# Will this change to a Trainium2 kernel pass its check?

The kernel runs 3 model parts in a row (glmedge, zamba, falcon3) on the 8 cores of one Trainium2 chip. It is written with Tile and Bass and kept as a source tree under src/, which a build step joins into one file. The check builds it, runs it in the instruction-level simulator with the race detector on, and compares the outputs with a reference. The source before the change passes.

## The change

~~~diff
--- a/src/common/sems.py
+++ b/src/common/sems.py
@@ -1,7 +1,7 @@
 from types import SimpleNamespace
 from src.common import exchange, stream
 NAMES = """
-    const_dve const_pool early angles small steps vec_pe vec_dve x0 x1 x2
+    const_dve const_pool early angles small steps wk wv vec_pe vec_dve x0 x1 x2
     prep_pe prep_dve tab_dve tab_pe tab_act own_act own_pool stat_act norm_act norm_pe bc_act
     qkv_pe qkv_act qkv_dve perm_pe v_act
     att_pe att_max att_act att_dve att_tp att_pt att_pv att_mix
--- a/src/falcon3/plan.py
+++ b/src/falcon3/plan.py
@@ -12,5 +12,5 @@
     ("part", "weights", S5 + 3264, [128, 256], BF16), ("fsum", "keys", 4096, [128, 2, 512], F32), ("fy", "keys", 8192, [128, 16, 2, 16], BF16),
 ]
 K, V, Q, WK, WV, O = (8, 9), (3, 2), (10, 0), 11, 1, (8, 9)
-FULL_K, FULL_V, FULL_Q, FULL_WK, FULL_WV, FULL_O = (32, 64), (96, 96), (64, 96), 32, 96, (64, 96)
+FULL_K, FULL_V, FULL_Q, FULL_WK, FULL_WV, FULL_O = (32, 64), (96, 96), (64, 64), 32, 96, (64, 96)
 
--- a/src/glmedge/loads.py
+++ b/src/glmedge/loads.py
@@ -1,12 +1,16 @@
 from src.common import exchange, stream
-from src.glmedge import plan
+from src.glmedge import plan, prep
 def _w(k, name):
     return k.ins["glmedge_" + name]
 def first(k):
     to = stream.view(k, plan.WKV, 2, 16, 128)
-    kv = (plan.WKV, None, [(to[:, i], _w(k, n).rearrange("(p k) c -> p k c", k=16)) for i, n in enumerate(("w_k", "w_v"))])
+    kv = [(to[:, i], _w(k, n).rearrange("(p k) c -> p k c", k=16)) for i, n in enumerate(("w_k", "w_v"))]
+    k.sp.dma_start(out=kv[0][0], in_=kv[0][1]).then_inc(k.s.wk, 16)
     to, of = stream.view(k, plan.WQ, 16, 256), _w(k, "w_q").rearrange("(p k) c -> p k c", k=16)
-    return [kv, (plan.WQ, None, [(to[:, a:a + 8, :], of[:, a:a + 8, :]) for a in (0, 8)])]
+    stream.emit(k, [(plan.WQ, None, [(to[:, a:a + 8, :], of[:, a:a + 8, :]) for a in (0, 8)])])
+    prep.fetch(k, 1)
+    k.sp.dma_start(out=kv[1][0], in_=kv[1][1]).then_inc(k.s.wv, 16)
+    prep.fetch(k, 2)
 def _columns(k, first, half, free=(None, None)):
     to, out = stream.area(k, first, 3, 2, 16, 384), []
     for i, name in enumerate(("w_gate", "w_up")):
--- a/src/glmedge/plan.py
+++ b/src/glmedge/plan.py
@@ -13,5 +13,5 @@
     ("sq", "scratch", 11776, [128, 2, 2, 128], BF16),
 ]
 WKV, WQ, WO, WGU, WD = 0, 1, 2, (3, 6), (9, 10, 0)
-FULL_WD = (32, 32, 64)
+FULL_WD = (32, 32, 32)
 
--- a/src/glmedge/prep.py
+++ b/src/glmedge/prep.py
@@ -13,14 +13,14 @@
     k.dve.wait_ge(s.angles, 32)
     for to, of in ((t.cosd, t.cosn), (t.sind, t.sinn)):
         k.dve.tensor_copy(to[:, :, 0:64].rearrange("p b (i two) -> p b i two", two=2), of[:].unsqueeze(3).to_broadcast([128, 3, 32, 2])).then_inc(s.tab_dve, 1)
-def transpose(k, b):
+def transpose(k, b, span=range(4)):
     t, s = k.t, k.s
     chunks = t.x[:, b, :].rearrange("p (q k) -> p q k", k=16)
     if b == 0:
         k.pe.wait_ge(s.const_dve, consts.IDENT)
         k.dve.wait_ge(s.tab_dve, 1)
     k.pe.wait_ge((s.x0, s.x1, s.x2)[b], 16)
-    for g in range(4):
+    for g in span:
         n, half = 4 * b + g, k.bank[g % 2][:].bitcast(BF16)
         if n >= 2:
             k.pe.wait_ge(s.prep_dve, n - 1)
@@ -37,11 +37,12 @@
     k.act.wait_ge(k.s.stat_act, b + 1)
     k.act.wait_ge(k.s.const_dve, consts.IDENT)
     norm.root(k, slice(b, b + 1), 2048, k.t.eps6, 2 * b)
-def scale_tables(k):
+def scale_tables(k, b):
     k.dve.wait_ge(k.s.tab_act, 2)
-    k.dve.wait_ge(k.s.bc_act, 3)
+    k.dve.wait_ge(k.s.bc_act, b + 1)
     for table in (k.t.cosT, k.t.sinT):
-        k.dve.tensor_tensor(out=table[:], in0=table[:], in1=k.t.bc[:, 0:3, :].rearrange("p b t -> p (b t)"), op=OP.mult).then_inc(k.s.tab_dve, 1)
+        part = table[:, b * 128:(b + 1) * 128]
+        k.dve.tensor_tensor(out=part, in0=part, in1=k.t.bc[:, b, :], op=OP.mult).then_inc(k.s.tab_dve, 1)
 def warm(k, n):
     k.pe.wait_ge(k.s.const_dve, 1)
     for _ in range(n):
--- a/src/glmedge/qkv.py
+++ b/src/glmedge/qkv.py
@@ -7,7 +7,7 @@
     x, out = t.xg[:, :, b * 128:(b + 1) * 128], ps[:, i * 128:(i + 1) * 128]
     if i == 0:
         if b == 0:
-            k.pe.wait_ge(s.full[plan.WKV], 32)
+            k.pe.wait_ge(s.wk, 16)
         elif b == 2:
             k.pe.wait_ge(s.v_act, 1)
         k.pe.wait_ge(s.prep_dve, 4 * b + 4)
@@ -17,6 +17,8 @@
         w = kv[:, 0] if i == 0 else q[:, :, i * 128 - 128:i * 128]
         matmul.run(k, out, [(w[:, c, :], x[:, c, :]) for c in range(16)])
         return
+    if b == 0:
+        k.pe.wait_ge(s.wv, 16)
     matmul.run(k, out, [(x[:, c, :], kv[:, 1, c, :]) for c in range(16)]).then_inc(s.qkv_pe, 1)
     k.act.wait_ge(s.qkv_pe, b + 1)
     if b == 2:
@@ -32,7 +34,7 @@
     k.pe.wait_ge(s.qkv_dve, 3 * b)
     k.pe.matmul(ps[:, 0:384], t.perm[:], t.raw[:, b % 2].rearrange("p i t -> p (i t)"), start=True, stop=True).then_inc(s.perm_pe, 1)
     k.dve.wait_ge(s.qkv_act, b + 1)
-    k.dve.wait_ge(s.tab_dve, 5)
+    k.dve.wait_ge(s.tab_dve, 5 + 2 * b)
     k.dve.wait_ge(s.qkv_dve, 3 * b)
     k.dve.tensor_tensor(out=t.ra[:], in0=t.raw[:, b % 2], in1=table(t.cosT), op=OP.mult).then_inc(s.qkv_dve, 1)
     k.dve.wait_ge(s.perm_pe, b + 1)
--- a/src/schedule.py
+++ b/src/schedule.py
@@ -12,40 +12,47 @@
 FRONT, REAR = (0, 1), (2, 3)
 def start(k):
     vectors.gain(k)
-    for b in range(3):
-        prep.fetch(k, b)
+    prep.fetch(k, 0)
     vectors.angles(k)
-    stream.emit(k, loads.first(k))
+    loads.first(k)
     vectors.load(k)
     for layer_loads in (loads.early, vectors.steps, loads.late, zloads.early, floads.keys, zloads.last, floads.loads, floads.last):
         stream.emit(k, layer_loads(k))
     k.act.preload_act_table_set(norm.TABLE)
     consts.emit(k)
     prep.gain(k)
+def rotary(k, b):
+    norm.spread(k, b, 5, 2 * b + 2)
+    prep.scale_tables(k, b)
+    qkv.rotate(k, b)
 def glmedge(k):
     prep.warm(k, 24)
-    for b in range(3):
-        prep.transpose(k, b)
-        prep.statistics(k, b)
+    prep.transpose(k, 0)
+    prep.statistics(k, 0)
+    prep.warm(k, 16)
+    qkv.project(k, 0, 0)
     prep.double(k)
     prep.turn_tables(k)
-    norm.spread(k, 0, 5, 6, 3)
-    prep.scale_tables(k)
-    prep.warm(k, 40)
-    for i in range(4):
-        qkv.project(k, 0, i)
+    qkv.project(k, 0, 1)
+    qkv.project(k, 0, 2)
+    prep.transpose(k, 1)
+    qkv.project(k, 0, 3)
     qkv.values(k, 0)
+    prep.statistics(k, 1)
     qkv.project(k, 1, 0)
-    qkv.rotate(k, 0)
+    rotary(k, 0)
+    prep.transpose(k, 2, FRONT)
     qkv.project(k, 1, 1)
+    prep.transpose(k, 2, REAR)
     qkv.project(k, 1, 2)
     attention.scores(k, 0)
     attention.exponents(k, 0)
     attention.divide(k, 0)
     qkv.project(k, 1, 3)
     qkv.values(k, 1)
+    prep.statistics(k, 2)
     qkv.project(k, 2, 0)
-    qkv.rotate(k, 1)
+    rotary(k, 1)
     attention.transpose(k, 0)
     qkv.project(k, 2, 1)
     attention.mix(k, 0)
@@ -56,7 +63,7 @@
     qkv.project(k, 2, 3)
     qkv.values(k, 2)
     attention.transpose(k, 1)
-    qkv.rotate(k, 2)
+    rotary(k, 2)
     attention.mix(k, 1)
     prep.own(k)
     attention.scores(k, 2)
~~~

## Review

The diff splits the scaling of the rotary tables by batch and reorders src/schedule.py. Which waits and counts do transpose, statistics, turn_tables, double and scale_tables in src/glmedge/prep.py use today?

~~~text
$ cat -n src/glmedge/prep.py | sed -n '1,80p'
1	from src.common import consts, norm, vectors
2	from src.common.types import AF, BF16, OP
3	from src.glmedge import plan
4	def fetch(k, b):
5	    sem = (k.s.x0, k.s.x1, k.s.x2)[b]
6	    k.sp.dma_start(out=k.t.x[:, b, :], in_=k.ins["glmedge_x"][b * 128:(b + 1) * 128, :]).then_inc(sem, 16)
7	def gain(k):
8	    t, s = k.t, k.s
9	    k.dve.wait_ge(s.early, 16)
10	    k.dve.tensor_copy(t.gainf[:], t.gain[:]).then_inc(s.tab_dve, 1)
11	def double(k):
12	    t, s = k.t, k.s
13	    k.dve.wait_ge(s.angles, 32)
14	    for to, of in ((t.cosd, t.cosn), (t.sind, t.sinn)):
15	        k.dve.tensor_copy(to[:, :, 0:64].rearrange("p b (i two) -> p b i two", two=2), of[:].unsqueeze(3).to_broadcast([128, 3, 32, 2])).then_inc(s.tab_dve, 1)
16	def transpose(k, b):
17	    t, s = k.t, k.s
18	    chunks = t.x[:, b, :].rearrange("p (q k) -> p q k", k=16)
19	    if b == 0:
20	        k.pe.wait_ge(s.const_dve, consts.IDENT)
21	        k.dve.wait_ge(s.tab_dve, 1)
22	    k.pe.wait_ge((s.x0, s.x1, s.x2)[b], 16)
23	    for g in range(4):
24	        n, half = 4 * b + g, k.bank[g % 2][:].bitcast(BF16)
25	        if n >= 2:
26	            k.pe.wait_ge(s.prep_dve, n - 1)
27	        for i in range(4):
28	            last = k.pe.transpose(half[:, i * 128:(i + 1) * 128], chunks[:, :, 4 * g + i], t.ident[:])
29	        last.then_inc(s.prep_pe, 1)
30	        k.dve.wait_ge(s.prep_pe, n + 1)
31	        k.dve.tensor_tensor(out=t.xg[:, 4 * g:4 * g + 4, b * 128:(b + 1) * 128], in0=half[:, 0:512].rearrange("p (i t) -> p i t", i=4),
32	                            in1=t.gainf[:, 4 * g:4 * g + 4].unsqueeze(2).to_broadcast([128, 4, 128]), op=OP.mult).then_inc(s.prep_dve, 1)
33	def statistics(k, b):
34	    k.act.wait_ge((k.s.x0, k.s.x1, k.s.x2)[b], 16)
35	    k.act.wait_ge(k.s.stat_act, b)
36	    k.act.activation(k.t.junk[:], k.t.x[:, b, :], AF.Square, accum_out=k.t.ss[:, b:b + 1]).then_inc(k.s.stat_act, 1)
37	    k.act.wait_ge(k.s.stat_act, b + 1)
38	    k.act.wait_ge(k.s.const_dve, consts.IDENT)
39	    norm.root(k, slice(b, b + 1), 2048, k.t.eps6, 2 * b)
40	def scale_tables(k):
41	    k.dve.wait_ge(k.s.tab_act, 2)
42	    k.dve.wait_ge(k.s.bc_act, 3)
43	    for table in (k.t.cosT, k.t.sinT):
44	        k.dve.tensor_tensor(out=table[:], in0=table[:], in1=k.t.bc[:, 0:3, :].rearrange("p b t -> p (b t)"), op=OP.mult).then_inc(k.s.tab_dve, 1)
45	def warm(k, n):
46	    k.pe.wait_ge(k.s.const_dve, 1)
47	    for _ in range(n):
48	        k.pe.matmul(k.bank[7][:, 0:128], k.t.ones[:], k.t.ones[:], start=True, stop=True)
49	def turn_tables(k):
50	    t, s = k.t, k.s
51	    k.pe.wait_ge(s.tab_dve, 3)
52	    for i, (bank, of, to) in enumerate(((4, t.cosd, t.cosT), (6, t.sind, t.sinT))):
53	        half = k.bank[bank][:].bitcast(BF16)
54	        for b in range(3):
55	            last = k.pe.transpose(half[:, b * 128:(b + 1) * 128], of[:, b, :], t.ident[:])
56	        last.then_inc(s.tab_pe, 1)
57	        k.act.wait_ge(s.tab_pe, i + 1)
58	        k.act.copy(to[:], half[:, 0:384]).then_inc(s.tab_act, 1)
59	def own(k):
60	    t, s, half = k.t, k.s, k.bank[5][:].bitcast(BF16)
61	    k.pe.wait_ge(s.small, vectors.SMALL)
62	    for m in range(2):
63	        for b in range(3):
64	            k.pe.transpose(half[:, m * 384 + b * 128:m * 384 + (b + 1) * 128], t.xown[:, b, m * 128:(m + 1) * 128], t.ident[:])
65	    vectors.turn(k, half[:, 768:800])
66	    k.act.wait_ge(s.vec_pe, 1)
67	    k.act.copy(t.vec[:], half[:, 768:800]).then_inc(s.own_act, 1)
68	    k.act.copy(t.xT[:], half[:, 0:768].rearrange("p (m t) -> p m t", m=2)).then_inc(s.own_act, 1)
69	    k.pool.wait_ge(s.own_act, 2)
70	    for m in range(2):
71	        k.pool.tensor_scalar(out=t.xTg[:, m, :], in0=t.xT[:, m, :], scalar1=t.vec[:, vectors.GM + m:vectors.GM + m + 1], scalar2=None, op0=OP.mult).then_inc(s.own_pool, 1)
~~~

src/glmedge/prep.py shows transpose in banks 0 and 1, turn_tables in 4 and 6, warm in 7, and norm.root called with 2*b. The diff calls norm.spread(k, b, 5, 2*b+2) per batch; which bank, norm_act threshold and bc_act counts does src/common/norm.py give?

~~~text
$ cat -n src/common/norm.py | sed -n '1,60p'
1	from src.common.types import AF, F32
2	TABLE = "natural_log_exp_and_others"
3	PLAN = [
4	    ("ss", "state", 13824, [128, 12], F32), ("rs", "state", 13888, [128, 12], F32), ("eight", "state", 13952, [128, 8], F32),
5	    ("bc", "state", 9216, [128, 6, 128], F32),
6	]
7	def gathered(k, n, parts, width, eps):
8	    k.act.wait_ge(k.s.norm_act, 3 * n - 3)
9	    k.act.activation(k.t.eight[:], parts, AF.Copy, accum_out=k.t.ss[:, n:n + 1]).then_inc(k.s.norm_act, 1)
10	    root(k, slice(n, n + 1), width, eps, 3 * n - 2)
11	def root(k, cols, width, eps, before):
12	    t, s = k.t, k.s
13	    k.act.wait_ge(s.norm_act, before)
14	    k.act.activation(t.rs[:, cols], t.ss[:, cols], AF.Ln, bias=eps[:], scale=1.0 / width).then_inc(s.norm_act, 1)
15	    k.act.wait_ge(s.norm_act, before + 1)
16	    k.act.activation(t.rs[:, cols], t.rs[:, cols], AF.Exp, scale=-0.5).then_inc(s.norm_act, 1)
17	def spread(k, n, bank, ready, count=1, first=0):
18	    t, s, ps = k.t, k.s, k.bank[bank][:, first:first + 128 * count]
19	    k.pe.wait_ge(s.norm_act, ready)
20	    k.pe.wait_ge(s.bc_act, n)
21	    for i in range(count):
22	        last = k.pe.matmul(ps[:, i * 128:(i + 1) * 128], t.rs[:, n + i:n + i + 1].to_broadcast([128, 128]), t.identf[:], start=True, stop=True)
23	    last.then_inc(s.norm_pe, count)
24	    k.act.wait_ge(s.norm_pe, n + count)
25	    k.act.copy(t.bc[:, n % 6:n % 6 + count, :], ps.rearrange("p (i t) -> p i t", i=count)).then_inc(s.bc_act, count)
26	def partial(k, squares, out, last=True):
27	    blocks = squares.shape[1]
28	    for m in range(blocks):
29	        ins = k.pe.matmul(out, squares[:, m, :], k.t.ones[:, 0:1], start=m == 0, stop=m == blocks - 1)
30	    if last:
31	        ins.then_inc(k.s.ss_pe, 1)
32	def attach(k, count, ps, message):
33	    k.dve.wait_ge(k.s.ss_pe, count)
34	    k.dve.tensor_copy(message.bitcast(F32), ps).then_inc(k.s.ss_dve, 1)
~~~

The qkv.py hunks of the diff change waits: which PSUM banks do project, values and rotate in src/glmedge/qkv.py use, and which waits guard them?

~~~text
$ cat -n src/glmedge/qkv.py | sed -n '1,60p'
1	from src.common import consts, matmul, stream
2	from src.common.types import AF, OP
3	from src.glmedge import plan
4	def project(k, b, i):
5	    t, s, ps = k.t, k.s, k.bank[2 + b % 2]
6	    kv, q = stream.view(k, plan.WKV, 2, 16, 128), stream.view(k, plan.WQ, 16, 256)
7	    x, out = t.xg[:, :, b * 128:(b + 1) * 128], ps[:, i * 128:(i + 1) * 128]
8	    if i == 0:
9	        if b == 0:
10	            k.pe.wait_ge(s.full[plan.WKV], 32)
11	        elif b == 2:
12	            k.pe.wait_ge(s.v_act, 1)
13	        k.pe.wait_ge(s.prep_dve, 4 * b + 4)
14	    elif (i, b) == (1, 0):
15	        k.pe.wait_ge(s.full[plan.WQ], 32)
16	    if i < 3:
17	        w = kv[:, 0] if i == 0 else q[:, :, i * 128 - 128:i * 128]
18	        matmul.run(k, out, [(w[:, c, :], x[:, c, :]) for c in range(16)])
19	        return
20	    matmul.run(k, out, [(x[:, c, :], kv[:, 1, c, :]) for c in range(16)]).then_inc(s.qkv_pe, 1)
21	    k.act.wait_ge(s.qkv_pe, b + 1)
22	    if b == 2:
23	        k.act.wait_ge(s.qkv_dve, 3)
24	    k.act.copy(t.raw[:, b % 2], ps[:, 0:384].rearrange("p (i t) -> p i t", i=3)).then_inc(s.qkv_act, 1)
25	def rotate(k, b):
26	    t, s, ps = k.t, k.s, k.bank[4]
27	    three, cols = [128, 3, 128], slice(b * 128, (b + 1) * 128)
28	    table = lambda a: a[:, cols].unsqueeze(1).to_broadcast(three)
29	    k.pe.wait_ge(s.const_dve, consts.PERM)
30	    k.pe.wait_ge(s.tab_act, 2)
31	    k.pe.wait_ge(s.qkv_act, b + 1)
32	    k.pe.wait_ge(s.qkv_dve, 3 * b)
33	    k.pe.matmul(ps[:, 0:384], t.perm[:], t.raw[:, b % 2].rearrange("p i t -> p (i t)"), start=True, stop=True).then_inc(s.perm_pe, 1)
34	    k.dve.wait_ge(s.qkv_act, b + 1)
35	    k.dve.wait_ge(s.tab_dve, 5)
36	    k.dve.wait_ge(s.qkv_dve, 3 * b)
37	    k.dve.tensor_tensor(out=t.ra[:], in0=t.raw[:, b % 2], in1=table(t.cosT), op=OP.mult).then_inc(s.qkv_dve, 1)
38	    k.dve.wait_ge(s.perm_pe, b + 1)
39	    k.dve.tensor_tensor(out=t.rb[:], in0=ps[:, 0:384].rearrange("p (i t) -> p i t", i=3), in1=table(t.sinT), op=OP.mult).then_inc(s.qkv_dve, 1)
40	    k.dve.wait_ge(s.qkv_dve, 3 * b + 2)
41	    k.dve.tensor_tensor(out=t.rot[:, :, cols], in0=t.ra[:], in1=t.rb[:], op=OP.add).then_inc(s.qkv_dve, 1)
42	def values(k, b):
43	    k.act.wait_ge(k.s.norm_act, 2 * b + 2)
44	    k.act.activation(k.t.v[:, b, :], k.bank[2 + b % 2][:, 384:512], AF.Copy, scale=k.t.rs[:, b:b + 1]).then_inc(k.s.v_act, 1)
~~~

norm.spread has PE wait for norm_act and for bc_act n, which the earlier spreads' ACT copies increment. Hazards: bank 5 against attention, junk, x, cosT and gainf outliving their old lifetime, tab_dve counts, weight slots. Where does src/glmedge/plan.py place these tiles?

~~~text
$ cat -n src/glmedge/plan.py | sed -n '1,20p'
1	from src.common.types import BF16, F32
2	SCALE = 0.088388348
3	PLAN = [
4	    ("x", "gather", 12384, [128, 3, 2048], BF16), ("xg", "gather", 24768, [128, 16, 384], BF16),
5	    ("xT", "state", 0, [128, 2, 384], BF16), ("xTg", "state", 1536, [128, 2, 384], F32), ("x1", "state", 4608, [128, 2, 384], F32),
6	    ("x2", "state", 7680, [128, 2, 384], BF16), ("hid", "message", 12928, [128, 6, 384], BF16),
7	    ("p", "keys", 0, [128, 6, 384], BF16), ("pT", "keys", 4608, [128, 2, 3, 384], BF16), ("junk", "keys", 9216, [128, 2048], BF16),
8	    ("cosd", "keys", 13312, [128, 3, 128], BF16), ("sind", "keys", 14080, [128, 3, 128], BF16), ("stat", "keys", 14848, [128, 4, 6], F32),
9	    ("cosT", "scratch", 0, [128, 384], F32), ("sinT", "scratch", 1536, [128, 384], F32), ("raw", "scratch", 3072, [128, 2, 3, 128], BF16),
10	    ("ra", "scratch", 5632, [128, 3, 128], F32), ("rb", "scratch", 7168, [128, 3, 128], F32), ("rot", "scratch", 8704, [128, 3, 384], BF16),
11	    ("v", "scratch", 11008, [128, 3, 128], BF16),
12	    ("gs", "scratch", 0, [128, 2, 384], F32), ("us", "scratch", 3072, [128, 2, 384], F32), ("silu", "scratch", 6144, [128, 2, 384], F32),
13	    ("sq", "scratch", 11776, [128, 2, 2, 128], BF16),
14	]
15	WKV, WQ, WO, WGU, WD = 0, 1, 2, (3, 6), (9, 10, 0)
16	FULL_WD = (32, 32, 64)
~~~

The qkv.py look showed project in banks 2 and 3 and rotate in bank 4, with one tab_dve wait of 5. From the attention calls in the src/schedule.py hunk: which banks does src/glmedge/attention.py use and what guards them?

~~~text
$ cat -n src/glmedge/attention.py | sed -n '1,80p'
1	from src.common import consts, exchange, softmax
2	from src.common.types import BF16
3	from src.glmedge import plan
4	def scores(k, b):
5	    t, s, n = k.t, k.s, (b + 1) * 128
6	    if b == 0:
7	        k.pe.wait_ge(s.const_pool, consts.MASKS)
8	        k.pe.wait_ge(s.tab_act, 2)
9	    k.pe.wait_ge(s.qkv_dve, 3 * b + 3)
10	    for h in range(2):
11	        ps, u = k.bank[6 + h], 2 * b + h
12	        if b > 0:
13	            k.pe.wait_ge(s.att_act, u - 1)
14	        k.pe.matmul(ps[:, :n], t.rot[:, 1 + h, b * 128:(b + 1) * 128], t.rot[:, 0, :n], start=True, stop=False)
15	        k.pe.matmul(ps[:, n - 128:n], t.ident[:], t.mask[:], start=False, stop=True).then_inc(s.att_pe, 1)
16	def exponents(k, b):
17	    t, s, n, two = k.t, k.s, (b + 1) * 128, slice(2 * b, 2 * b + 2)
18	    k.dve.wait_ge(s.att_pe, 2 * b + 2)
19	    softmax.shift(k, k.psum[:, 6:8, 0:n], [t.stat[:, i, two] for i in range(4)], plan.SCALE, s.att_max, 2 * b)
20	    k.act.wait_ge(s.att_max, 2 * b + 2)
21	    for u in (2 * b, 2 * b + 1):
22	        softmax.exponent(k, t.p[:, u, :n], k.bank[6 + u % 2][:, :n], t.stat[:, 1, u:u + 1], t.stat[:, 2, u:u + 1], plan.SCALE).then_inc(s.att_act, 1)
23	def divide(k, b):
24	    t, s, n, two = k.t, k.s, (b + 1) * 128, slice(2 * b, 2 * b + 2)
25	    k.dve.wait_ge(s.att_act, 2 * b + 2)
26	    rows = [(t.p[:, u, :n], t.stat[:, 3, u:u + 1]) for u in (2 * b, 2 * b + 1)]
27	    softmax.divide(k, rows, [t.stat[:, i, two] for i in range(4)], s.att_dve, 3 * b)
28	def transpose(k, b):
29	    t, s, half = k.t, k.s, k.bank[0][:].bitcast(BF16)
30	    k.pe.wait_ge(s.prep_dve, 12)
31	    k.pe.wait_ge(s.att_pt, b)
32	    for h in range(2):
33	        k.pe.wait_ge(s.att_dve, 3 * b + h + 2)
34	        for r in range(b + 1):
35	            last = k.pe.transpose(half[:, h * 384 + r * 128:h * 384 + (r + 1) * 128], t.p[:, 2 * b + h, r * 128:(r + 1) * 128], t.ident[:])
36	    last.then_inc(s.att_tp, 1)
37	    k.act.wait_ge(s.att_tp, b + 1)
38	    k.act.copy(t.pT[:, :, 0:b + 1, b * 128:(b + 1) * 128], half[:, 0:768].rearrange("p (h r t) -> p h r t", h=2, r=3)[:, :, 0:b + 1, :]).then_inc(s.att_pt, 1)
39	def mix(k, b):
40	    t, s, ps = k.t, k.s, k.bank[1]
41	    k.pe.wait_ge(s.v_act, b + 1)
42	    k.pe.wait_ge(s.att_mix, b)
43	    k.pe.wait_ge(s.att_pt, b + 1)
44	    for h in range(2):
45	        for r in range(b + 1):
46	            last = k.pe.matmul(ps[:, h * 128:(h + 1) * 128], t.v[:, r, :], t.pT[:, h, r, b * 128:(b + 1) * 128], start=r == 0, stop=r == b)
47	    last.then_inc(s.att_pv, 1)
48	    k.act.wait_ge(s.att_pv, b + 1)
49	    k.act.copy(t.m_mix[:, b, :], ps[:, 0:256]).then_inc(s.att_mix, 1)
50	    k.pool.wait_ge(s.att_mix, b + 1)
51	    exchange.send(k, exchange.MIX, b, t.m_mix[:, b, :], s.sent)
~~~

The diff reorders src/schedule.py, and the spreads of batches 1 and 2 now run in bank 5 between attention steps. What order does the present glmedge function give to the engines?

~~~text
$ cat -n src/schedule.py | sed -n '1,80p'
1	from src.common import consts, norm, outputs, stream, vectors
2	from src.common.kernel import Kernel
3	from src.glmedge import attention, down, ffn, loads, oproj, prep, qkv
4	from src.falcon3 import attend, final, keys, tokens
5	from src.falcon3 import loads as floads
6	from src.falcon3 import oproj as foproj
7	from src.falcon3 import qkv as fqkv
8	from src.zamba import conv, dt, gate, link, project, scan
9	from src.zamba import loads as zloads
10	from src.zamba import oproj as zoproj
11	from src.zamba import prep as zprep
12	FRONT, REAR = (0, 1), (2, 3)
13	def start(k):
14	    vectors.gain(k)
15	    for b in range(3):
16	        prep.fetch(k, b)
17	    vectors.angles(k)
18	    stream.emit(k, loads.first(k))
19	    vectors.load(k)
20	    for layer_loads in (loads.early, vectors.steps, loads.late, zloads.early, floads.keys, zloads.last, floads.loads, floads.last):
21	        stream.emit(k, layer_loads(k))
22	    k.act.preload_act_table_set(norm.TABLE)
23	    consts.emit(k)
24	    prep.gain(k)
25	def glmedge(k):
26	    prep.warm(k, 24)
27	    for b in range(3):
28	        prep.transpose(k, b)
29	        prep.statistics(k, b)
30	    prep.double(k)
31	    prep.turn_tables(k)
32	    norm.spread(k, 0, 5, 6, 3)
33	    prep.scale_tables(k)
34	    prep.warm(k, 40)
35	    for i in range(4):
36	        qkv.project(k, 0, i)
37	    qkv.values(k, 0)
38	    qkv.project(k, 1, 0)
39	    qkv.rotate(k, 0)
40	    qkv.project(k, 1, 1)
41	    qkv.project(k, 1, 2)
42	    attention.scores(k, 0)
43	    attention.exponents(k, 0)
44	    attention.divide(k, 0)
45	    qkv.project(k, 1, 3)
46	    qkv.values(k, 1)
47	    qkv.project(k, 2, 0)
48	    qkv.rotate(k, 1)
49	    attention.transpose(k, 0)
50	    qkv.project(k, 2, 1)
51	    attention.mix(k, 0)
52	    qkv.project(k, 2, 2)
53	    attention.scores(k, 1)
54	    attention.exponents(k, 1)
55	    attention.divide(k, 1)
56	    qkv.project(k, 2, 3)
57	    qkv.values(k, 2)
58	    attention.transpose(k, 1)
59	    qkv.rotate(k, 2)
60	    attention.mix(k, 1)
61	    prep.own(k)
62	    attention.scores(k, 2)
63	    attention.exponents(k, 2)
64	    attention.divide(k, 2)
65	    oproj.project(k, 0)
66	    attention.transpose(k, 2)
67	    attention.mix(k, 2)
68	    oproj.residual(k, 0)
69	    oproj.project(k, 1)
70	    oproj.hand_over(k, 0)
71	    oproj.residual(k, 1)
72	    oproj.project(k, 2)
73	    oproj.hand_over(k, 1)
74	    oproj.residual(k, 2)
75	    feed(k, 0, lambda: (oproj.hand_over(k, 2), oproj.tell(k)))
76	    feed(k, 1)
77	    feed(k, 2)
78	    feed(k, 3)
79	    feed(k, 4)
80	    down.project(k, 0, FRONT + REAR)
~~~

The diff gives the first weights the semaphores wk and wv in place of full[WKV], and lowers FULL_Q and FULL_WD. Which lines of src/ set or use full, the FULL_ counts, tab_dve and cosT?

~~~text
$ grep -rnE 'FULL_|\.full|tab_dve|bc_act|t\.cosT|WKV|qkv_dve, [0-9]|x[012], 16|x_|\.junk' src
src/common/norm.py:20:    k.pe.wait_ge(s.bc_act, n)
src/common/norm.py:25:    k.act.copy(t.bc[:, n % 6:n % 6 + count, :], ps.rearrange("p (i t) -> p i t", i=count)).then_inc(s.bc_act, count)
src/common/outputs.py:24:            k.sp.dma_start(out=k.outs[i][b * 128:(b + 1) * 128, :], in_=k.stage[i][b][:, :], max_dma_last_dim=512)
src/common/stream.py:25:            k.sp.dma_start(out=out, in_=source).then_inc(k.s.full[slot], 16)
src/common/sems.py:5:    prep_pe prep_dve tab_dve tab_pe tab_act own_act own_pool stat_act norm_act norm_pe bc_act
src/common/sems.py:12:    fd_pe fd_act fd_dve mx_pe gt_dve gt_act zo_pe zo_dve zo_act za_pe x3_dve
src/common/sems.py:13:    kt_pe kt_dve kt_act fx_dve fx_act fx_pool fx_pe x3_here fin_here
src/common/sems.py:22:    s.full = ring("full", stream.SLOTS)
src/zamba/project.py:12:            k.pe.wait_ge(s.full[plan.PG], plan.FULL_PG)
src/zamba/project.py:14:                k.pe.wait_ge(s.full[plan.V[i]], plan.FULL_V[i])
src/zamba/project.py:36:    k.dve.wait_ge(s.bc_act, 7 + b)
src/zamba/project.py:45:                k.pe.wait_ge(s.full[plan.Z[i]], plan.FULL_Z[i])
src/zamba/gate.py:11:    k.dve.wait_ge(s.mx_pe, 2 * b + 2)
src/zamba/gate.py:31:        k.pe.wait_ge(s.bc_act, 9)
src/zamba/gate.py:34:        k.pe.wait_ge(s.bc_act, 10)
src/zamba/gate.py:36:        k.pe.wait_ge(s.fx_act, 5)
src/zamba/plan.py:19:FULL_PG, FULL_V, FULL_Z, FULL_O = 64, (64, 64), (64, 32), (64, 64)
src/zamba/scan.py:33:        k.dve.wait_ge(s.mx_pe, group_of(q - 4) + 1)
src/zamba/scan.py:48:    last.then_inc(s.mx_pe, 1)
src/zamba/oproj.py:8:            k.pe.wait_ge(s.full[plan.O[i]], plan.FULL_O[i])
src/zamba/oproj.py:32:    k.dve.wait_ge(s.bc_act, 10 + b)
src/glmedge/down.py:8:            k.pe.wait_ge(s.full[plan.WD[i]], plan.FULL_WD[i])
src/glmedge/down.py:47:    k.pe.wait_ge(k.s.bc_act, (7, 7, 9)[b])
src/glmedge/plan.py:15:WKV, WQ, WO, WGU, WD = 0, 1, 2, (3, 6), (9, 10, 0)
src/glmedge/plan.py:16:FULL_WD = (32, 32, 64)
src/glmedge/attention.py:9:    k.pe.wait_ge(s.qkv_dve, 3 * b + 3)
src/glmedge/ffn.py:17:        k.pe.wait_ge(s.full[plan.WGU[half] + up], 32)
src/glmedge/ffn.py:34:    k.dve.wait_ge(s.bc_act, 4 + b)
src/glmedge/loads.py:6:    to = stream.view(k, plan.WKV, 2, 16, 128)
src/glmedge/loads.py:7:    kv = (plan.WKV, None, [(to[:, i], _w(k, n).rearrange("(p k) c -> p k c", k=16)) for i, n in enumerate(("w_k", "w_v"))])
src/glmedge/qkv.py:6:    kv, q = stream.view(k, plan.WKV, 2, 16, 128), stream.view(k, plan.WQ, 16, 256)
src/glmedge/qkv.py:10:            k.pe.wait_ge(s.full[plan.WKV], 32)
src/glmedge/qkv.py:15:        k.pe.wait_ge(s.full[plan.WQ], 32)
src/glmedge/qkv.py:23:        k.act.wait_ge(s.qkv_dve, 3)
src/glmedge/qkv.py:32:    k.pe.wait_ge(s.qkv_dve, 3 * b)
src/glmedge/qkv.py:35:    k.dve.wait_ge(s.tab_dve, 5)
src/glmedge/qkv.py:36:    k.dve.wait_ge(s.qkv_dve, 3 * b)
src/glmedge/qkv.py:37:    k.dve.tensor_tensor(out=t.ra[:], in0=t.raw[:, b % 2], in1=table(t.cosT), op=OP.mult).then_inc(s.qkv_dve, 1)
src/glmedge/qkv.py:39:    k.dve.tensor_tensor(out=t.rb[:], in0=ps[:, 0:384].rearrange("p (i t) -> p i t", i=3), in1=table(t.sinT), op=OP.mult).then_inc(s.qkv_dve, 1)
src/glmedge/qkv.py:40:    k.dve.wait_ge(s.qkv_dve, 3 * b + 2)
(115 lines in all)
~~~

loads.first in the diff bypasses stream.emit for K and V. How does src/common/stream.py keep its count of full for each slot?

~~~text
$ cat -n src/common/stream.py | sed -n '1,60p'
1	from src.common import exchange
2	from src.common.types import BF16
3	SLOTS, SLOT_BYTES, LATE = 12, 8192, 11
4	PLAN = [
5	    ("weights", "weights", 0, [128, LATE, SLOT_BYTES // 2], BF16),
6	    ("late", "gather", exchange.SPARE, [128, SLOT_BYTES // 2], BF16),
7	]
8	def view(k, slot, *dims):
9	    flat = k.t.weights[:, slot, :] if slot < LATE else k.t.late[:]
10	    n = 1
11	    for d in dims:
12	        n *= d
13	    names = " ".join(f"d{j}" for j in range(len(dims)))
14	    return flat[:, 0:n].rearrange(f"p ({names}) -> p {names}", **{f"d{j}": d for j, d in enumerate(dims)})
15	def area(k, slot, count, *dims):
16	    flat = k.t.weights[:, slot:slot + count, :].rearrange("p s c -> p (s c)")
17	    names = " ".join(f"d{j}" for j in range(len(dims)))
18	    return flat.rearrange(f"p ({names}) -> p {names}", **{f"d{j}": d for j, d in enumerate(dims)})
19	def emit(k, loads):
20	    for slot, free, parts in loads:
21	        if free is not None:
22	            k.sp.wait_ge(*free)
23	        assert len(parts) == 2
24	        for out, source in parts:
25	            k.sp.dma_start(out=out, in_=source).then_inc(k.s.full[slot], 16)
~~~

attention.py uses banks 6, 7, 0 and 1, not 5. From prep.py lines 60-64, own waits on PE for small and transposes into bank 5, and the new schedule puts rotary(2) with its spread two calls before. Do the loads in src/common/vectors.py make small imply any wait on bc_act?

~~~text
$ cat -n src/common/vectors.py | sed -n '1,60p'
1	import concourse.bass as bass
2	from src.common.types import BF16, F32
3	PLAN = [
4	    ("rows", "const", 4864, [32, 128], BF16), ("vec", "const", 5120, [128, 32], F32), ("heads", "const", 5248, [128, 3, 8], BF16),
5	    ("gain", "const", 5312, [128, 16], BF16), ("gainf", "const", 5344, [128, 16], F32), ("wdt", "const", 5408, [128, 16, 8], BF16),
6	    ("cosn", "const", 5664, [128, 3, 32], BF16), ("sinn", "const", 5856, [128, 3, 32], BF16), ("xown", "state", 12288, [128, 3, 256], BF16),
7	]
8	GM, ZA, GO, FA, COS, SIN, TAPS = 0, 2, 4, 8, 10, 11, 12
9	SMALL = 16 * 16
10	def gain(k):
11	    k.sp.dma_start(out=k.t.gain[:], in_=k.ins["glmedge_g_a"].rearrange("(p k) -> p k", k=16)).then_inc(k.s.early, 16)
12	def angles(k):
13	    for tile, name in ((k.t.cosn, "cos"), (k.t.sinn, "sin")):
14	        k.sp.dma_start(out=tile[:], in_=k.ins["glmedge_" + name].rearrange("(b p) i -> p b i", p=128)).then_inc(k.s.angles, 16)
15	def load(k):
16	    t, ins = k.t, k.ins
17	    put = lambda out, source: k.sp.dma_start(out=out, in_=source).then_inc(k.s.small, 16)
18	    put(t.xown[:], ins["glmedge_x"].rearrange("(b p) d -> p b d", p=128)[:, :, bass.ds(k.pid * 256, 256)])
19	    for row, n, name in ((GM, 2, "glmedge_g_m"), (ZA, 2, "zamba_g_a"), (GO, 4, "zamba_g_o"), (FA, 2, "falcon3_g_a")):
20	        put(t.rows[row:row + n, :], ins[name].rearrange("(m p) -> m p", p=128))
21	    put(t.rows[COS:COS + 1, :], ins["falcon3_cos"][:, :])
22	    put(t.rows[SIN:SIN + 1, :], ins["falcon3_sin"][:, :])
23	    taps, pair = ins["zamba_taps"], k.pid // 2
24	    for b in range(4):
25	        put(t.rows[TAPS + 4 * b:TAPS + 4 * b + 4, :], taps[:, bass.ds(k.pid * 512 + b * 128, 128)])
26	    put(t.rows[TAPS + 16:TAPS + 20, 0:64], taps[:, bass.ds(pair * 64 + 4096, 64)])
27	    put(t.rows[TAPS + 16:TAPS + 20, 64:128], taps[:, bass.ds(pair * 64 + 4352, 64)])
28	    for i, name in enumerate(("dt_bias", "a_log", "skip")):
29	        put(t.heads[:, i, :], ins["zamba_" + name][:].unsqueeze(0).to_broadcast([128, 8]))
30	def steps(k):
31	    k.sp.dma_start(out=k.t.wdt[:], in_=k.ins["zamba_w_dt"].rearrange("(k p) c -> p k c", p=128)).then_inc(k.s.steps, 16)
32	    return []
33	def turn(k, half):
34	    k.pe.wait_ge(k.s.small, SMALL)
35	    k.pe.transpose(half, k.t.rows[:], k.t.ident[0:32, 0:32]).then_inc(k.s.vec_pe, 1)
~~~

The wide grep showed full[slot] used in glmedge and zamba but stopped at 40 of 115 lines, so the tab_dve waits and slot 0 users stay open. Which lines of src/ name tab_dve, stat_act, a slot plan line, or a release in an emitted load?

~~~text
$ grep -rnE 'tab_dve|stat_act|s\.small|^[A-Z, ]+ = .*[(]|\(k\.s\.[a-z_0-9]+, [0-9]+\)|\(s\.[a-z_0-9]+, [0-9]+\), \[' src
src/main.py:2:ALL = ("core_a", "core_b", "hbm")
src/main.py:3:QUAD = ("core_a", "core_b")
src/schedule.py:12:FRONT, REAR = (0, 1), (2, 3)
src/common/norm.py:9:    k.act.activation(k.t.eight[:], parts, AF.Copy, accum_out=k.t.ss[:, n:n + 1]).then_inc(k.s.norm_act, 1)
src/common/norm.py:31:        ins.then_inc(k.s.ss_pe, 1)
src/common/norm.py:34:    k.dve.tensor_copy(message.bitcast(F32), ps).then_inc(k.s.ss_dve, 1)
src/common/outputs.py:3:PLAN = [("nat", "state", 12288, [128, 3, 256], BF16)]
src/common/outputs.py:10:    last.then_inc(k.s.out_pe, 1)
src/common/outputs.py:13:        k.act.wait_ge(k.s.y_sent, 48)
src/common/outputs.py:14:    k.act.copy(k.t.nat[:, b, :], half[:, 0:256]).then_inc(k.s.out_act, 1)
src/common/util.py:7:GROUPS = [list(range(8))]
src/common/vectors.py:11:    k.sp.dma_start(out=k.t.gain[:], in_=k.ins["glmedge_g_a"].rearrange("(p k) -> p k", k=16)).then_inc(k.s.early, 16)
src/common/vectors.py:14:        k.sp.dma_start(out=tile[:], in_=k.ins["glmedge_" + name].rearrange("(b p) i -> p b i", p=128)).then_inc(k.s.angles, 16)
src/common/vectors.py:17:    put = lambda out, source: k.sp.dma_start(out=out, in_=source).then_inc(k.s.small, 16)
src/common/vectors.py:31:    k.sp.dma_start(out=k.t.wdt[:], in_=k.ins["zamba_w_dt"].rearrange("(k p) c -> p k c", p=128)).then_inc(k.s.steps, 16)
src/common/vectors.py:34:    k.pe.wait_ge(k.s.small, SMALL)
src/common/vectors.py:35:    k.pe.transpose(half, k.t.rows[:], k.t.ident[0:32, 0:32]).then_inc(k.s.vec_pe, 1)
src/common/exchange.py:3:KIND = ("mix", "x1", "part", "x2", "zpart")
src/common/exchange.py:5:WIDTH = (256, 258, 258, 258, 258)
src/common/sems.py:5:    prep_pe prep_dve tab_dve tab_pe tab_act own_act own_pool stat_act norm_act norm_pe bc_act
src/common/types.py:4:GROUPS = [list(range(8))]
src/build.py:13:SRC = Path(__file__).resolve().parent
src/build.py:14:NAME = (SRC / "NAME").read_text().strip()
src/build.py:15:FUNCS = (ast.FunctionDef, ast.AsyncFunctionDef, ast.Lambda)
src/build.py:16:COMPS = (ast.ListComp, ast.SetComp, ast.DictComp, ast.GeneratorExp)
src/zamba/project.py:31:        k.pe.wait_ge(k.s.out_act, 2)
src/zamba/plan.py:18:PG, V, Z, O = 2, (1, 3), (4, 5), (6, 7)
src/zamba/loads.py:14:    out = [(plan.PG, (s.oproj_pe, 3), [(to[:, :, 64 * i:64 * i + 64], u[:, :, bass.ds(pair * 64 + c, 64)]) for i, c in enumerate((4096, 4352))])]
src/zamba/loads.py:22:        out.append((slot, (k.s.ffn_pe, 12), [(to[:, j], of[:, 2 * i + j]) for j in range(2)]))
src/glmedge/down.py:53:    k.pool.wait_ge(k.s.add_pe, 3)
src/glmedge/plan.py:15:WKV, WQ, WO, WGU, WD = 0, 1, 2, (3, 6), (9, 10, 0)
src/glmedge/ffn.py:4:STEPS = ((0, 0), (1, 0), (2, 0), (0, 1), (1, 1), (2, 1))
src/glmedge/ffn.py:5:READY = (12, 15, 18)
src/glmedge/ffn.py:6:BANKS = ((4, 6), (7, 3))
src/glmedge/ffn.py:12:    k.pe.wait_ge(k.s.own_act, 2)
src/glmedge/loads.py:22:    for i, free in enumerate((None, None, (k.s.qkv_pe, 3))):
src/glmedge/qkv.py:35:    k.dve.wait_ge(s.tab_dve, 5)
src/glmedge/qkv.py:44:    k.act.activation(k.t.v[:, b, :], k.bank[2 + b % 2][:, 384:512], AF.Copy, scale=k.t.rs[:, b:b + 1]).then_inc(k.s.v_act, 1)
src/glmedge/prep.py:10:    k.dve.tensor_copy(t.gainf[:], t.gain[:]).then_inc(s.tab_dve, 1)
src/glmedge/prep.py:15:        k.dve.tensor_copy(to[:, :, 0:64].rearrange("p b (i two) -> p b i two", two=2), of[:].unsqueeze(3).to_broadcast([128, 3, 32, 2])).then_inc(s.tab_dve, 1)
(56 lines in all)
~~~

The order of the PE write and the ACT read of bank 5 would rest on waits alone if nothing else orders them. Which lines of docs/ say how the race detector orders two engines on one PSUM bank?

~~~text
$ grep -rnE '[Rr]ace detect|happens.before|vector clock|same bank' docs
(library or docs, not printed)
~~~

The loads of slot 0 after WKV decide FULL_WD and FULL_Q, and the release of x decides statistics running late. Which releases does src/glmedge/loads.py wait for before it fills slot 0?

~~~text
$ cat -n src/glmedge/loads.py | sed -n '1,45p'
1	from src.common import exchange, stream
2	from src.glmedge import plan
3	def _w(k, name):
4	    return k.ins["glmedge_" + name]
5	def first(k):
6	    to = stream.view(k, plan.WKV, 2, 16, 128)
7	    kv = (plan.WKV, None, [(to[:, i], _w(k, n).rearrange("(p k) c -> p k c", k=16)) for i, n in enumerate(("w_k", "w_v"))])
8	    to, of = stream.view(k, plan.WQ, 16, 256), _w(k, "w_q").rearrange("(p k) c -> p k c", k=16)
9	    return [kv, (plan.WQ, None, [(to[:, a:a + 8, :], of[:, a:a + 8, :]) for a in (0, 8)])]
10	def _columns(k, first, half, free=(None, None)):
11	    to, out = stream.area(k, first, 3, 2, 16, 384), []
12	    for i, name in enumerate(("w_gate", "w_up")):
13	        of = _w(k, name).rearrange("(k p) c -> p k c", p=128)[:, :, 384 * half:384 * half + 384]
14	        out.append((first + i, free[i], [(to[:, i, a:a + 8, :], of[:, a:a + 8, :]) for a in (0, 8)]))
15	    return out
16	def early(k):
17	    to, of = stream.view(k, plan.WO, 16, 256), _w(k, "w_o").rearrange("(k p) c -> p k c", p=128)
18	    return [(plan.WO, None, [(to[:, a:a + 8, :], of[:, a:a + 8, :]) for a in (0, 8)])] + _columns(k, plan.WGU[0], 0, (None, (k.s.recv[exchange.MIX][0], 16)))
19	def late(k):
20	    k.sp.wait_ge(k.s.recv[exchange.X1][2], 16)
21	    out, of = _columns(k, plan.WGU[1], 1), _w(k, "w_down").rearrange("(j p) c -> p j c", p=128)
22	    for i, free in enumerate((None, None, (k.s.qkv_pe, 3))):
23	        to = stream.view(k, plan.WD[i], 2, 2048)
24	        out.append((plan.WD[i], free, [(to[:, j], of[:, 2 * i + j]) for j in range(2)]))
25	    return out
~~~

The docs/ page 02-psum.md says unordered accesses by two engines to one bank and quadrant are reported whatever their bytes, and vectors.load has no wait on bc_act. Slot 0's second load waits qkv_pe 3 (src/glmedge/loads.py:22); later users of slot 0 and of x and junk stay open. Does the check report bank 5 between own and spread(2)?

## Verdict

1. The change runs norm.spread per batch, so the spread of batch 2 in bank 5 moves from the front to rotary(k, 2), with mix(1) and prep.own next.
2. Before, spread's ACT copy (norm.py:25) reached bc_act 3 before scale_tables; rotate(0)'s DVE work followed it, and PE waited for qkv_dve 3 (attention.py:9) long before own.
3. Now spread(2) has PE write bank 5 and ACT read it. PE then passes rotate(2), whose waits are const_dve PERM, tab_act 2, qkv_act 3 and qkv_dve 6 (qkv.py:29-32), and mix(1), whose waits are v_act 2, att_mix 1 and att_pt 2. Each is met by work ahead of ACT's bank 5 copy. own waits only for small, from loads without a wait on bc_act, then transposes into bank 5 (prep.py:60-64).
4. Closed: tab_dve reaches 5, 7, 9 for rotate; norm_act 2b+2 matches root's two increments; spread(1) and spread(2) wait bc_act n; banks 0 and 1 are held by prep_dve 12 (attention.py:30); bank 2 by v_act 1; FULL_WD 32 matches slot 0's two DMAs of 16.
5. Open: falcon3's release of slot 0, and later writers over x and junk; these likely hold.
6. The heaviest risk: own's PE write and the ACT copy of spread(2) in bank 5 are unordered, so a data race.

Forecast: data race.

## The check

~~~text
tile_stack_glmedge_zamba_falcon3.py: 41 modules, 1573 lines
E   concourse.bass_interp.WorkerRaceCondition: Worker process crashed during simulation: 1 (exit code 1), 2 (exit code 1), 3 (exit code 1), 4 (exit code 1), 5 (exit code 1), 6 (exit code 1), 7 (exit code 1), 8 (exit code 1)
E   Worker 1 raised bass_rust.PsumBankConflict: PSUM bank conflict (core 0): PE WRITE(psum) and the earlier Activation READ(psum) both use PSUM bank 5, partitions 0-31, and nothing orders them: the earlier instruction is Activation instruction #27 and engine PE is only synchronized with Activation instructions through #26. Two engines may not access one 2048-byte PSUM bank within the same 32-partition quadrant at the same time, reads included and whether or not their bytes overlap (here partitions 0-127 on Activation and 0-127 on PE): the bank is one single-ported RAM per partition and the hardware does not arbitrate. On trn2 the NEFF runs to completion and NRT reports TRAINIUM_NC_ERROR_TYPE_PSUM_COLLISION (NRT_EXEC_COMPLETED_WITH_ERR, code 1004), a colliding read can return corrupted data and a colliding Activation or DVE write is mostly dropped; measured for every pairing of a PE write, an Activation read or write and a DVE read or write in one block, clean across quadrants and across banks. Order the two with a semaphore wait, or put them on different banks. (neuron-cc's scheduler
E   Prior Instruction I-843 : ACT TensorCopy wait:S[norm_pe]>=3 out=[dt.float32@timed_kernel/bc_124_set+256:[[768, 128], [1, 128]]] in=[dt.float32@psum_set+2560:[[4096, 128], [1, 128]]]  update:S[bc_act]++1 layer=timed_kernel
E   Current Instruction I-873 :  PE Matmult wait:S[small]>=256 out=[dt.bfloat16@psum_set+5120:[[8192, 128], [1, 128]]] in=[dt.bfloat16@timed_kernel/ident_101_set:[[128, 128], [1, 128]], dt.bfloat16@timed_kernel/xown_120_set:[[768, 128], [1, 128]]] start_tensor_calc=True stop_tensor_calc=True is_transpose=True tile_size=(128, 128) tile_position=(0, 0)  layer=timed_kernel
E   Prior READ AP: PhysicalAccessPattern(ap=[[4096, 128], [1, 128]], offset=2560, dtype=dt.float32, dynamic_ap_info=None, memref='psum', memsetref='psum_set', shape_register=None, bass_ap=None)
E   Current WRITE AP: PhysicalAccessPattern(ap=[[8192, 128], [1, 128]], offset=5120, dtype=dt.bfloat16, dynamic_ap_info=None, memref='psum', memsetref='psum_set', shape_register=None, bass_ap=None)
E   Prior Instruction Traceback:
E     File "test_sim_stack_glmedge_zamba_falcon3.py", line 1161, in test_tile_stack_glmedge_zamba_falcon3
E       _rtest()
E     File "test_sim_stack_glmedge_zamba_falcon3.py", line 867, in test_tile_stack_glmedge_zamba_falcon3
E       _ret = tile_stack_glmedge_zamba_falcon3_kernel(tc, ins, outs)
E     File "src/main.py:16, in tile_stack_glmedge_zamba_falcon3_kernel
E       schedule__run(tc, ins, outs)
E     File "src/schedule.py:218, in schedule__run
E       schedule__glmedge(k)
E     File "src/schedule.py:66, in schedule__glmedge
E       schedule__rotary(k, 2)
E     File "src/schedule.py:25, in schedule__rotary
E       common_norm__spread(k, b, 5, 2 * b + 2)
E     File "src/common/norm.py:25, in common_norm__spread
E       k.act.copy(t.bc[:, n % 6:n % 6 + count, :], ps.rearrange("p (i t) -> p i t", i=count)).then_inc(s.bc_act, count)
E   Current Instruction Traceback:
E     File "test_sim_stack_glmedge_zamba_falcon3.py", line 1161, in test_tile_stack_glmedge_zamba_falcon3
E       _rtest()
E     File "test_sim_stack_glmedge_zamba_falcon3.py", line 867, in test_tile_stack_glmedge_zamba_falcon3
E       _ret = tile_stack_glmedge_zamba_falcon3_kernel(tc, ins, outs)
E     File "src/main.py:16, in tile_stack_glmedge_zamba_falcon3_kernel
E       schedule__run(tc, ins, outs)
E     File "src/schedule.py:218, in schedule__run
E       schedule__glmedge(k)
E     File "src/schedule.py:68, in schedule__glmedge
E       glmedge_prep__own(k)
E     File "src/glmedge/prep.py:65, in glmedge_prep__own
E       k.pe.transpose(half[:, m * 384 + b * 128:m * 384 + (b + 1) * 128], t.xown[:, b, m * 128:(m + 1) * 128], t.ident[:])
E   (The other workers' errors are in this exception's `raised`, and on stderr.)
1 failed
~~~

## Finding the cause

The check reports the bank 5 conflict: the ACT copy of spread(2) and the first transpose of own, with nothing ordering them. This patch adds the missing wait on bc_act in own. Does the kernel then pass, or does the check stop at another place, such as the open questions on slot 0, x and junk?

The message names PsumBankConflict on bank 5: PE writes it in prep.own while the Activation copy of norm.spread for batch 2 (src/common/norm.py:25), which increments bc_act to 3, is not ordered before it. The change replaced the early spread of three batches by one spread in each rotary call of src/schedule.py, so the last copy now comes two calls before own. After its spread matmul, PE meets the waits of rotate(2) and mix(1), besides the one on const_dve: tab_act 2, qkv_act 3, qkv_dve 6, v_act 2, att_mix 1 and att_pt 2. The ACT work behind each of them precedes the copy, and small belongs to DMA loads. In the old order, rotate(0) on DVE followed bc_act 3, and PE waited for its qkv_dve increment. A PE wait for bc_act 3 in own restores the order.

~~~diff
--- a/src/glmedge/prep.py
+++ b/src/glmedge/prep.py
@@ -60,6 +60,7 @@
 def own(k):
     t, s, half = k.t, k.s, k.bank[5][:].bitcast(BF16)
     k.pe.wait_ge(s.small, vectors.SMALL)
+    k.pe.wait_ge(s.bc_act, 3)
     for m in range(2):
         for b in range(3):
             k.pe.transpose(half[:, m * 384 + b * 128:m * 384 + (b + 1) * 128], t.xown[:, b, m * 128:(m + 1) * 128], t.ident[:])
~~~

The kernel likely passes. The wait for bc_act 3 is met by an ACT copy that depends on PE work ahead of own, so it likely adds no deadlock. The remaining doubt is the later use of slot 0, x and junk, whose lines were not read.

~~~text
tile_stack_glmedge_zamba_falcon3.py: 41 modules, 1574 lines
Relative error of output 0 in the simulator: 4.443e-03
Relative error of output 1 in the simulator: 6.790e-03
Relative error of output 2 in the simulator: 7.848e-03
1 passed
~~~

## Why

In src/schedule.py the change replaces one early norm.spread of three batches by a spread in each rotary call, so the ACT copy out of PSUM bank 5 for batch 2 (src/common/norm.py:25) now comes two calls before prep.own, whose PE transposes write that bank. The PE waits in rotate(2), mix(1) and own are all met without this copy. The first run raised PsumBankConflict on bank 5 between the copy and own's first transpose. With a PE wait for bc_act 3 added in own as the only further edit, the check passed. In these versions, bank 5 held where PE's waits ahead of own's transposes covered the copy for batch 2, through qkv_dve before the change and through bc_act in the passing version, and failed where none covered it.

Read before the verdict: src/glmedge/prep.py:1-80, src/common/norm.py:1-60, src/glmedge/qkv.py:1-60, src/glmedge/plan.py:1-20, src/glmedge/attention.py:1-80, src/schedule.py:1-80, src/common/stream.py:1-60, src/common/vectors.py:1-60, src/glmedge/loads.py:1-45.
